# Will this change to a Trainium2 kernel pass its check?

The kernel runs 3 model parts in a row (lintf, moonenc, read2) on the 8 cores of one Trainium2 chip. It is written with Tile and Bass and kept as a source tree under src/, which a build step joins into one file. The check builds it, runs it in the instruction-level simulator with the race detector on, and compares the outputs with a reference. The source before the change passes.

## The change

~~~diff
--- a/src/common/arena.py
+++ b/src/common/arena.py
@@ -5,7 +5,7 @@
     for name, size in sizes:
         ZONES[name] = (at, size)
         at += size
-_lay([("const", 4608), ("turnw", 37440), ("table", 55296), ("read", 13120),
+_lay([("const", 6656), ("turnw", 37440), ("table", 55296), ("read", 13120),
       ("wo", 16384), ("mlp", 16384), ("qkv", 8192), ("x", 12288), ("norm", 12288), ("hid", 6144), ("keep", 28256)])
 END = max(a + n for a, n in ZONES.values())
 class Zone:
--- a/src/common/consts.py
+++ b/src/common/consts.py
@@ -9,7 +9,7 @@
         self.pick = z.put("pick", [P, 176], BF)
         self.ones = z.put("ones", [P, P], BF)
         self.half = z.put("half", [P, 1], F32)
-        self.raw = z.put("raw", [P, 64], BF)
+        self.vec = z.put("vec", [P, 1024], BF)
         self.cols = z.put("cols", [P, 64], F32)
         self.bv = z.put("bv", [P, P], BF)
         self.rows = z.put("rows", [P, 1024], BF)
--- /dev/null
+++ b/src/common/vectors.py
@@ -0,0 +1,13 @@
+from src.common.names import AF
+def turn(pe, c, psum, at, n, width, blocks):
+    src = c.vec[at : at + n, :width].rearrange("v (p j) -> v j p", j=blocks)
+    step = n + n % 2
+    for j in range(blocks):
+        out = psum[: width // blocks, j * step : j * step + n]
+        last = pe.transpose(out, src[:, j, :], c.ident[at : at + n, at : at + n])
+    return last
+def out(act, cols, psum, n, blocks):
+    step = n + n % 2
+    src = psum[:, : blocks * step].rearrange("p (j v) -> p j v", v=step)[:, :, :n]
+    return act.activation(cols.rearrange("p (j v) -> p j v", v=n), src, AF.Copy)
+
--- a/src/lintf/config.py
+++ b/src/lintf/config.py
@@ -6,8 +6,8 @@
 NEXT, LATE_N = 416, 304
 LATE = ((5, "act"), (7, "act"), (6, "act"), (5, "act"), (7, "dve"), (6, "act"), (5, "dve"), (7, "act"), (6, "dve"), (5, "act"), (7, "dve"), (5, "act"))
 LATE_WINDOWS = (range(0, 4), range(4, 12))
-G_A, B_A, B_QK, G_M, B_M, B_UP = 0, 8, 16, 18, 26, 34
-EARLY = 18
-NEG_B, B_ONE = 54, 56
-ROW_O, ROW_D = 0, 32
+G_A, B_A, G_M, B_M = ([4 * j + v for j in range(8)] for v in range(4))
+B_UP = 48
+VEC, VEC_UP = 0, 64
+ROW_O, ROW_D, ROW_QK = 0, 32, 96
 
--- a/src/lintf/loads.py
+++ b/src/lintf/loads.py
@@ -1,8 +1,9 @@
 import concourse.bass as bass
 from src.common.names import P
 from src.lintf import config as C
-def _col(c, ins, name, at, n):
-    return c.raw[:, at : at + n], ins[name].rearrange("(p j) -> p j", p=P)
+def _row(tile, partition, vector, at=0):
+    n = vector.shape[-1]
+    return tile[partition : partition + 1, at : at + n], vector[None, :]
 def own(L, ins, pid):
     rows = ins["x"].rearrange("(i s r) c -> s i r c", s=8, r=16)[bass.ds(pid, 1)]
     return {"l.xo": (L.xo[:], rows.rearrange("s i r c -> (s i) r c"))}
@@ -13,22 +14,18 @@
     out = {f"l.x{i}": (L.x[:, i, :], x[i * P : (i + 1) * P, :]) for i in range(C.TILES)}
     for n, w in (("q", L.wq), ("k", L.wk), ("v", L.wv)):
         out["l.w" + n] = w[:], ins["w_" + n].rearrange(by_dim, j=8)
-    out |= {
-        "l.g_a": _col(c, ins, "g_a", C.G_A, 8),
-        "l.b_a": _col(c, ins, "b_a", C.B_A, 8),
-        "l.b_q": _col(c, ins, "b_q", C.B_QK, 1),
-        "l.b_k": _col(c, ins, "b_k", C.B_QK + 1, 1),
+    for n, name in enumerate(("g_a", "b_a", "g_m", "b_m")):
+        out["l." + name] = _row(c.vec, C.VEC + n, ins[name])
+    return out | {
+        "l.b_q": _row(c.rows, C.ROW_QK, ins["b_q"]),
+        "l.b_k": _row(c.rows, C.ROW_QK, ins["b_k"], P),
         "l.b_v": (c.bv[:], ins["b_v"][:].partition_broadcast(P)),
-    }
-    return out | {
-        "l.b_o": (c.rows[C.ROW_O : C.ROW_O + 1, :], ins["b_o"][None, :]),
+        "l.b_o": _row(c.rows, C.ROW_O, ins["b_o"]),
         "l.wo0": (L.wo[:, :4, :], wo[:, :4, :]),
         "l.wo1": (L.wo[:, 4:, :], wo[:, 4:, :]),
-        "l.g_m": _col(c, ins, "g_m", C.G_M, 8),
-        "l.b_m": _col(c, ins, "b_m", C.B_M, 8),
-        "l.b_mup": _col(c, ins, "b_mup", C.B_UP, 4),
+        "l.b_mup": _row(c.vec, C.VEC_UP, ins["b_mup"]),
         "l.wu": (L.wu[:], ins["w_mup"].rearrange(by_dim, j=8)),
         "l.wd": (L.wd[:], ins["w_mdown"].rearrange(by_dim, j=4)),
-        "l.b_mdown": (c.rows[C.ROW_D : C.ROW_D + 1, :], ins["b_mdown"][None, :]),
+        "l.b_mdown": _row(c.rows, C.ROW_D, ins["b_mdown"]),
     }
 
--- a/src/lintf/merge.py
+++ b/src/lintf/merge.py
@@ -1,13 +1,9 @@
-from src.common import banks, exchange, mm, norm
+from src.common import banks, exchange, mm, norm, vectors
 from src.common.names import AF, OP
 from src.common.stream import RING
 from src.lintf import config as C
+from src.moonenc import config as MC
 from src.order import N
-def vectors(K):
-    pool, c, M = K.pool, K.c, K.lm
-    for n in ("g_m", "b_m", "b_mup"):
-        pool.wait_ge(K.ring[N["l." + n] % RING], 16 * (N["l." + n] // RING + 1))
-    pool.tensor_copy(c.cols[:, C.G_M : C.B_UP + 4], c.raw[:, C.G_M : C.B_UP + 4]).then_inc(M.po3, 1)
 def residual(K):
     pe, L, c = K.pe, K.l, K.c
     pe.wait_ge(K.lm.ac2, 7)
@@ -17,6 +13,16 @@
         at = slice(512 * n, 512 * n + 512)
         pairs = [(c.ident[:96, :96], L.xo[:, at]), (c.ones[0:1, :96], c.rows[C.ROW_O : C.ROW_O + 1, at])]
         mm.chain(pe, banks.bank(K.pairs, n)[:96, :], pairs, stop=False)
+def columns(K):
+    pe, act, c = K.pe, K.act, K.c
+    for n in ("l.b_mup", "m.g_a0", "m.g_m0", "m.g_a1", "m.g_m1"):
+        pe.wait_ge(K.ring[N[n] % RING], 16 * (N[n] // RING + 1))
+    up, gains = banks.half(K.pairs, 6)[:, :8], banks.half(K.pairs, 7)[: MC.KP, :16]
+    vectors.turn(pe, c, up, C.VEC_UP, 1, 512, 4)
+    vectors.turn(pe, c, gains, MC.VEC, 4, MC.D, MC.KB).then_inc(K.vec, 1)
+    act.wait_ge(K.vec, 3)
+    vectors.out(act, c.cols[:, C.B_UP : C.B_UP + 4], up, 1, 4).then_inc(K.vec, 1)
+    vectors.out(act, c.cols[: MC.KP, MC.GAIN : MC.GAIN + 16], gains, 4, MC.KB).then_inc(K.vec, 1)
 def sums(K):
     pe, L, M = K.pe, K.l, K.lm
     pe.wait_ge(M.land_mix, 16)
@@ -39,7 +45,7 @@
     dve.tensor_scalar(mv[:, 1:2], mv[:, 1:2], C.EPS, None, OP.add).then_inc(M.dv3, 1)
     pool.wait_ge(M.dv3, 3)
     norm.inverse(pool, rstd, mv[:, 1:2], K.c.half[:96]).then_inc(M.po3, 1)
-    dve.wait_ge(M.po3, 2)
+    dve.wait_ge(M.po3, 1)
     norm.minus(dve, nmr, mv[:, 0:1], rstd).then_inc(M.dv3, 1)
     norm.center(dve, L.xh2[:, :512], half[0], mv[:, 0:1], rstd).then_inc(M.dv3, 1)
     act.wait_ge(M.dv3, 4)
@@ -56,7 +62,7 @@
     act.wait_ge(M.pe3, 4)
     for j in range(8):
         src = banks.half(K.pairs, 2 + j // 5)[:, (j % 5) * 96 : (j % 5 + 1) * 96].rearrange("p (i r) -> p i r", r=16)
-        gain, bias = c[:, C.G_M + j : C.G_M + j + 1], c[:, C.B_M + j : C.B_M + j + 1]
+        gain, bias = c[:, C.G_M[j] : C.G_M[j] + 1], c[:, C.B_M[j] : C.B_M[j] + 1]
         if j < 5:
             dve.tensor_scalar(L.h2[:, :, j, :], src, gain, bias, OP.mult, OP.add).then_inc(M.dv3, 1)
         else:
--- a/src/lintf/mlp.py
+++ b/src/lintf/mlp.py
@@ -20,6 +20,7 @@
             out = acc[:, k * n * P : (k + 1) * n * P].rearrange("p (i s r) -> p i s r", i=n, r=16)
             last = mm.chain(pe, out, [(L.wu[:, j, :].rearrange("p (c m) -> p m c", m=4)[:, m, :], rows[:, j]) for j in range(8)])
         last.then_inc(M.up, 1)
+        act.wait_ge(K.vec, 5)
         act.wait_ge(M.up, g + 1)
         for k in range(2):
             m = 2 * (g % 2) + k
--- a/src/lintf/norm1.py
+++ b/src/lintf/norm1.py
@@ -1,17 +1,16 @@
-from src.common import banks, mm, norm
+from src.common import banks, mm, norm, vectors
 from src.common.names import AF, OP
 from src.common.stream import RING
 from src.lintf import config as C
 from src.order import N
-def vectors(K):
-    pool, c, M = K.pool, K.c, K.lm
-    for n in ("g_a", "b_a", "b_q", "b_k"):
-        pool.wait_ge(K.ring[N["l." + n] % RING], 16 * (N["l." + n] // RING + 1))
-    pool.tensor_copy(c.cols[:, : C.EARLY], c.raw[:, : C.EARLY]).then_inc(M.po1, 1)
-    pool.wait_ge(M.po1, 4)
-    b = c.cols[:, C.B_QK : C.B_QK + 2]
-    pool.tensor_scalar(c.cols[:, C.NEG_B : C.NEG_B + 2], b, -1.0, None, OP.mult).then_inc(M.po1, 1)
-    pool.tensor_scalar(c.cols[:, C.B_ONE : C.B_ONE + 2], b, 1.0, None, OP.add).then_inc(M.po1, 1)
+def columns(K):
+    pe, act, c = K.pe, K.act, K.c
+    for n in ("g_a", "b_a", "g_m", "b_m"):
+        pe.wait_ge(K.ring[N["l." + n] % RING], 16 * (N["l." + n] // RING + 1))
+    psum = banks.half(K.pairs, 3)
+    vectors.turn(pe, c, psum, C.VEC, 4, C.D, 8).then_inc(K.vec, 1)
+    act.wait_ge(K.vec, 1)
+    vectors.out(act, c.cols[:, :32], psum, 4, 8).then_inc(K.vec, 1)
 def stats(K, i):
     dve, L, M, n = K.dve, K.l, K.lm, N[f"l.x{i}"]
     dve.wait_ge(K.ring[n % RING], 16 * (n // RING + 1))
@@ -27,11 +26,9 @@
         dve.tensor_scalar(var, var, C.EPS, None, OP.add).then_inc(M.dv1, 1)
         pool.wait_ge(M.dv1, 4 * i + 3)
         norm.inverse(pool, rstd, var, K.c.half[:]).then_inc(M.po1, 1)
-        if i == 2:
-            vectors(K)
         if i < 5:
             stats(K, i + 1)
-        dve.wait_ge(M.po1, i + 1 if i < 3 else i + 4)
+        dve.wait_ge(M.po1, i + 1)
         if i < 3:
             norm.minus(dve, L.nmr[:, i : i + 1], mean, rstd).then_inc(M.dv1, 1)
             act.wait_ge(M.dv1, 4 * i + 5)
@@ -56,16 +53,17 @@
 def block(K, g, j):
     c = K.c.cols
     src = banks.half(K.pairs, j // 2)[:, (j % 2) * C.HALF : (j % 2 + 1) * C.HALF]
-    return K.l.hT[:, j, g * C.HALF : (g + 1) * C.HALF], src, c[:, C.G_A + j : C.G_A + j + 1], c[:, C.B_A + j : C.B_A + j + 1]
+    return K.l.hT[:, j, g * C.HALF : (g + 1) * C.HALF], src, c[:, C.G_A[j] : C.G_A[j] + 1], c[:, C.B_A[j] : C.B_A[j] + 1]
 def out_act(K, g, blocks):
     act, M = K.act, K.lm
-    act.wait_ge(M.po1, 4)
+    act.wait_ge(K.vec, 2)
     act.wait_ge(M.pe1, 3 if g == 0 else 9)
     for j in blocks:
         dst, src, gain, bias = block(K, g, j)
         act.activation(dst, src, AF.Identity, scale=gain, bias=bias).then_inc(M.ac1, 1)
 def out_dve(K, g, blocks):
     dve, M = K.dve, K.lm
+    dve.wait_ge(K.vec, 2)
     dve.wait_ge(M.pe1, 9)
     for j in blocks:
         dst, src, gain, bias = block(K, g, j)
--- a/src/lintf/program.py
+++ b/src/lintf/program.py
@@ -17,6 +17,7 @@
     def spin(bank, count):
         warm.spin(K.pe, K.c.ident, banks.bank(K.pairs, bank), count)
     start(K)
+    norm1.columns(K)
     spin(4, 10)
     norm1.rows(K)
     for i in range(3):
@@ -32,7 +33,6 @@
     project.sums(K, 1)
     project.elu_act(K, 1)
     project.elu_dve(K, 1)
-    merge.vectors(K)
     tables(K)
     mix.scores(K, lambda count: spin(6, count))
     mix.masked(K)
@@ -41,6 +41,7 @@
     mix.divided(K)
     mix.turned(K, lambda count: spin(5, count))
     merge.residual(K)
+    merge.columns(K)
     spin(5, 12)
     merge.sums(K)
     spin(5, 10)
--- a/src/lintf/project.py
+++ b/src/lintf/project.py
@@ -15,19 +15,24 @@
     pe, L, M = K.pe, K.l, K.lm
     q, k, v = (banks.bank(K.pairs, b)[:, : C.HALF] for b in BANKS[g])
     at = slice(g * C.HALF, (g + 1) * C.HALF)
+    row = slice(C.ROW_QK, C.ROW_QK + 1)
+    ones = K.c.ones[row, :].unsqueeze(1).to_broadcast([1, 3, P])
     if g == 0:
-        for n in ("wq", "wk", "wv"):
+        for n in ("b_q", "b_k", "wq", "wk", "wv"):
             pe.wait_ge(K.ring[N["l." + n] % RING], 16 * (N["l." + n] // RING + 1))
     steps = [(j, s) for j in range(C.KB) for s in "qkv"] if g == 0 else [(j, s) for s in "qkv" for j in range(C.KB)]
     for j, s in steps:
         start, stop = j == 0, j == C.KB - 1
         if g == 1 and start and s != "q":
             pe.wait_ge(M.dv1, 29 if s == "k" else 30)
+        if start and s != "v":
+            out, at_row = (q, 0) if s == "q" else (k, P)
+            pe.matmul(out.rearrange("p (i t) -> p i t", i=3), K.c.rows[row, at_row : at_row + P], ones, start=True, stop=False)
         if s == "q":
             wait_block(K, g, j)
-            last = pe.matmul(q, L.wq[:, j, :], L.hT[:, j, at], start=start, stop=stop)
+            last = pe.matmul(q, L.wq[:, j, :], L.hT[:, j, at], start=False, stop=stop)
         elif s == "k":
-            last = pe.matmul(k, L.wk[:, j, :], L.hT[:, j, at], start=start, stop=stop)
+            last = pe.matmul(k, L.wk[:, j, :], L.hT[:, j, at], start=False, stop=stop)
         else:
             for i in range(3):
                 tok = slice(g * C.HALF + i * P, g * C.HALF + (i + 1) * P)
@@ -35,14 +40,13 @@
         if stop:
             last.then_inc(M.pe1, 1)
 def elu_act(K, g):
-    act, L, M, c = K.act, K.l, K.lm, K.c.cols
-    act.wait_ge(M.po1, 6)
+    act, L, M = K.act, K.l, K.lm
     for n in range(2):
         act.wait_ge(M.pe1, 4 + n if g == 0 else 10 + n)
         if g == 1:
             act.wait_ge(M.dv1, 29 + n)
         src = banks.bank(K.pairs, BANKS[g][n])[:, : C.HALF]
-        act.activation(L.e[:, n, :], src, AF.Relu, scale=-1.0, bias=c[:, C.NEG_B + n : C.NEG_B + n + 1]).then_inc(M.ac1, 1)
+        act.activation(L.e[:, n, :], src, AF.Relu, scale=-1.0).then_inc(M.ac1, 1)
     for n in range(2):
         act.wait_ge(M.ac1, 12 + 8 * g + n)
         act.activation(L.e[:, n, :], L.e[:, n, :], AF.Exp, scale=-1.0).then_inc(M.ac1, 1)
@@ -52,7 +56,7 @@
     for n, out in enumerate((L.qT, L.kT)):
         dve.wait_ge(M.ac1, 14 + 8 * g + n)
         src = banks.bank(K.pairs, BANKS[g][n])[:, : C.HALF]
-        dve.scalar_tensor_tensor(out[:, at], src, c.cols[:, C.B_ONE + n : C.B_ONE + n + 1], L.e[:, n, :], OP.add, OP.max).then_inc(M.dv1, 1)
+        dve.scalar_tensor_tensor(out[:, at], src, 1.0, L.e[:, n, :], OP.add, OP.max).then_inc(M.dv1, 1)
     dve.wait_ge(M.pe1, 6 if g == 0 else 12)
     if g == 0:
         dve.wait_ge(K.ring[N["l.b_v"] % RING], 16 * (N["l.b_v"] // RING + 1))
--- a/src/moonenc/config.py
+++ b/src/moonenc/config.py
@@ -4,7 +4,7 @@
 SCALE = 0.138675049
 UP = (5, 5, 3)
 ON_ACT = (1, 4)
-GAIN = 38
+GAIN, VEC = 32, 32
 ROW = 64
 PE_A, AC_A, DV_A, PO_A = 5, 5, 12, 1
 PE_B, AC_B, DV_B = 3, 1, 4
--- a/src/moonenc/loads.py
+++ b/src/moonenc/loads.py
@@ -7,13 +7,12 @@
         out["m." + name] = c.turn_raw[:, n, :], rows.rearrange("s i r c -> (s i) r c")
     return out
 def loads(M, c, ins):
-    def gain(name, l, at):
-        return c.raw[: C.KP, at : at + 4], ins[name][l].rearrange("(p b) -> p b", b=4)
     by_dim = "(p b) c -> p b c"
     out = {"m.b_dn": (c.rows[C.ROW : C.ROW + 1, : 2 * C.D], ins["b_down"][:, :].rearrange("l c -> (l c)")[None, :])}
     for l in range(2):
-        for n, at in (("g_a", 0), ("g_m", 4)):
-            out[f"m.{n}{l}"] = gain(n, l, C.GAIN + 8 * l + at)
+        for k, n in enumerate(("g_a", "g_m")):
+            row = C.VEC + 2 * l + k
+            out[f"m.{n}{l}"] = c.vec[row : row + 1, : C.D], ins[n][l : l + 1, :]
         for n in "qkvo":
             out[f"m.w{n}{l}"] = M.w[n][:], ins["w_" + n][l].rearrange(by_dim, b=4)
         out[f"m.up{l}"] = M.up[: C.KP], ins["w_up"][l].rearrange(by_dim, b=4)
--- a/src/moonenc/mlp.py
+++ b/src/moonenc/mlp.py
@@ -26,7 +26,7 @@
     dve.wait_ge(T.dvC, dv0 + 2)
     meanwhile()
     normed.rows(K, M.x[:], T.dvC, T.poC, l * C.PO_C, dv0 + 2)
-    normed.turned(K, M.hM, C.GAIN + 8 * l + 4, 1, T.peC, T.acC, T.dvC, pe0 + 2, l * C.AC_C, dv0 + 2)
+    normed.turned(K, M.hM, C.GAIN + 2 * l + 1, 1, T.peC, T.acC, T.dvC, pe0 + 2, l * C.AC_C, dv0 + 2)
 def hidden(K, l):
     pe, act, M, T = K.pe, K.act, K.m, K.mm
     wait_load(K, f"up{l}")
--- a/src/moonenc/normed.py
+++ b/src/moonenc/normed.py
@@ -27,7 +27,8 @@
         engine.wait_ge(pe, pe0 + n + 1)
         for b in range(2):
             src, dst = bank[: C.KP, b * C.OWN : (b + 1) * C.OWN], out[: C.KP, 2 * n + b, :]
-            g = K.c.cols[: C.KP, gain + 2 * n + b : gain + 2 * n + b + 1]
+            at = gain + 4 * (2 * n + b)
+            g = K.c.cols[: C.KP, at : at + 1]
             if n == 0:
                 K.dve.tensor_scalar(dst, src, g, None, OP.mult).then_inc(mark, 1)
             else:
--- a/src/moonenc/program.py
+++ b/src/moonenc/program.py
@@ -8,7 +8,7 @@
 def prepare(K):
     K.pool.memset(K.m.hM[96:, 3, :], 1.0).then_inc(K.mm.vec, 1)
     for n, t in enumerate((K.m.qT, K.m.kT)):
-        K.pool.wait_ge(K.mm.vec, 4 + n)
+        K.pool.wait_ge(K.mm.vec, 3 + n)
         K.pool.memset(t[:], 0.0).then_inc(K.mm.vec, 1)
 def run(K):
     M, T = K.m, K.mm
@@ -17,7 +17,7 @@
     K.pool.wait_ge(K.lm.sent, 16 * 9)
     K.pool.sem_inc(T.vec, 1)
     for e in (K.pe, K.act, K.dve):
-        e.wait_ge(T.vec, 7)
+        e.wait_ge(T.vec, 6)
     fill.wait_all(K, K.pe, WINDOWS[0].stop)
     for l in range(2):
         K.dve.wait_ge(K.lm.y if l == 0 else T.dvC, 1 if l == 0 else C.DV_C)
@@ -27,7 +27,7 @@
         else:
             fill.window(K, WINDOWS[3])
             spin(4, 5)
-        normed.turned(K, M.hT, C.GAIN + 8 * l, 0, T.peA, T.acA, T.dvA, l * C.PE_A, l * C.AC_A, l * C.DV_A)
+        normed.turned(K, M.hT, C.GAIN + 2 * l, 0, T.peA, T.acA, T.dvA, l * C.PE_A, l * C.AC_A, l * C.DV_A)
         spin(4, 2)
         project.sums(K, l)
         project.turn_by_position(K, l)
--- a/src/moonenc/project.py
+++ b/src/moonenc/project.py
@@ -5,9 +5,8 @@
 from src.order import N
 def tables(K):
     pool, c, M = K.pool, K.c, K.mm
-    for n in ("g_a0", "g_m0", "g_a1", "g_m1", "cos", "sin"):
+    for n in ("cos", "sin"):
         pool.wait_ge(K.ring[N["m." + n] % RING], 16 * (N["m." + n] // RING + 1))
-    pool.tensor_copy(c.cols[: C.KP, C.GAIN : C.GAIN + 16], c.raw[: C.KP, C.GAIN : C.GAIN + 16]).then_inc(M.vec, 1)
     pool.tensor_scalar(c.turn[:, 0], c.turn_raw[:], C.SCALE, None, OP.mult).then_inc(M.vec, 1)
     pool.tensor_copy(c.turn[:, 1], c.turn_raw[:]).then_inc(M.vec, 1)
 def sums(K, l):
@@ -31,7 +30,7 @@
     src = qk[:, :, :, :32].rearrange("p t h (m two) -> p two t h m", two=2)
     dst = M.qkv[:, :, 0:2, :32].rearrange("p h t (m two) -> p two t h m", two=2)
     cos, sin = (K.c.turn[:, :, n, :].unsqueeze(2).to_broadcast([C.OWN, 2, 8, 16]) for n in range(2))
-    dve.wait_ge(T.vec, 3)
+    dve.wait_ge(T.vec, 2)
     dve.wait_ge(T.acA, ac0 + 4)
     for n, (part, table) in enumerate(((0, cos), (1, sin), (1, cos), (0, sin))):
         dve.tensor_tensor(M.tmp[:, n], src[:, part], table, OP.mult).then_inc(T.dvA, 1)
--- a/src/order.py
+++ b/src/order.py
@@ -1,7 +1,7 @@
-EARLY = ("l.g_a", "l.b_a", "l.b_q", "l.b_k")
+EARLY = ("l.g_a", "l.b_a", "l.g_m", "l.b_m")
 FIRST = (
-    "l.x0", "l.x1", "l.x2", "l.x3", "l.x4", "l.x5", "l.wq", "l.wk", "l.wv", "l.b_v",
-    "l.b_o", "l.wo0", "l.wo1", "l.g_m", "l.b_m", "l.b_mup", "l.wu", "l.wd", "l.b_mdown",
+    "l.x0", "l.x1", "l.x2", "l.x3", "l.x4", "l.x5", "l.b_q", "l.b_k", "l.wq", "l.wk", "l.wv", "l.b_v",
+    "l.b_o", "l.wo0", "l.wo1", "l.b_mup", "l.wu", "l.wd", "l.b_mdown",
     "m.g_a0", "m.g_m0", "m.g_a1", "m.g_m1", "m.b_dn",
 )
 OWN = ("l.xo", "m.cos", "m.sin")
--- a/src/schedule.py
+++ b/src/schedule.py
@@ -21,7 +21,7 @@
     nc = tc.nc
     K = SimpleNamespace(tc=tc, nc=nc, pe=nc.tensor, act=nc.scalar, dve=nc.vector, pool=nc.gpsimd, sp=nc.sync)
     K.pairs, K.ring, K.c = banks.place(nc), stream.ring(tc), Consts(nc)
-    K.made, K.end, K.end2, K.gone, K.gone2 = (tc.alloc_semaphore(n) for n in ("made", "end", "end2", "gone", "gone2"))
+    K.made, K.vec, K.end, K.end2, K.gone, K.gone2 = (tc.alloc_semaphore(n) for n in ("made", "vec", "end", "end2", "gone", "gone2"))
     K.l, K.lm = LintfPlan(nc), LintfMarks(tc)
     K.m, K.mm = MoonencPlan(nc, K.l.y), MoonencMarks(tc)
     K.r, K.rm = Read2Plan(nc, K.m.y), Read2Marks(tc)
~~~

## Review

The change moves per-channel vectors from column loads into row loads, with a new semaphore K.vec. First question: which lines across src/ use the consts tiles raw, cols and ident, and which lines increment or wait on po1?

~~~text
$ grep -rnE '\.raw|c\.rows|\.cols|\.ident|c\.ones|po1|po3|K\.vec|K\.made' src
src/schedule.py:24:    K.made, K.end, K.end2, K.gone, K.gone2 = (tc.alloc_semaphore(n) for n in ("made", "end", "end2", "gone", "gone2"))
src/schedule.py:51:    both = [K.c.ident, K.r.h2A, K.r.tab, K.r.tabT, K.r.tab4, *K.pairs]
src/common/consts.py:7:        self.ident = z.put("ident", [P, P], BF)
src/common/consts.py:12:        self.raw = z.put("raw", [P, 64], BF)
src/common/consts.py:13:        self.cols = z.put("cols", [P, 64], F32)
src/common/consts.py:21:        pool.memset(self.ident[:], 0.0).then_inc(made, 1)
src/common/consts.py:23:        pool.affine_select(out=self.ident[:], in_=self.ident[:], compare_op=OP.not_equal, fill=1.0, base=0, pattern=[[-1, P]], channel_multiplier=1).then_inc(made, 1)
src/common/consts.py:31:            nc.vector.tensor_reduce(self.pick[:, 80 : 80 + ROWS], self.ident[:].rearrange("p (s r) -> p r s", r=ROWS), AX.X, OP.add).then_inc(made, 1)
src/moonenc/mlp.py:16:    mm.turn(pe, K.c.ident, [(out[: C.KP, b * C.OWN : (b + 1) * C.OWN], x[:, b, :]) for b in range(4)]).then_inc(T.peC, 1)
src/moonenc/mlp.py:20:    warm.spin(pe, K.c.ident, banks.bank(K.pairs, 6), 1)
src/moonenc/mlp.py:34:    warm.spin(pe, K.c.ident, banks.bank(K.pairs, 6), 2)
src/moonenc/mlp.py:57:    mm.chain(pe, acc, [(K.c.ones[row, : C.OWN], K.c.rows[row, l * C.D : (l + 1) * C.D])], stop=False)
src/moonenc/project.py:10:    pool.tensor_copy(c.cols[: C.KP, C.GAIN : C.GAIN + 16], c.raw[: C.KP, C.GAIN : C.GAIN + 16]).then_inc(M.vec, 1)
src/moonenc/normed.py:24:        mm.turn(K.pe, K.c.ident, pairs).then_inc(pe, 1)
src/moonenc/normed.py:30:            g = K.c.cols[: C.KP, gain + 2 * n + b : gain + 2 * n + b + 1]
src/moonenc/loads.py:11:        return c.raw[: C.KP, at : at + 4], ins[name][l].rearrange("(p b) -> p b", b=4)
src/moonenc/loads.py:13:    out = {"m.b_dn": (c.rows[C.ROW : C.ROW + 1, : 2 * C.D], ins["b_down"][:, :].rearrange("l c -> (l c)")[None, :])}
src/moonenc/attend.py:10:        mm.turn(pe, K.c.ident, [(out[:, i * P : (i + 1) * P], x[:, 3 * n + i, 52:104]) for i in range(3)]).then_inc(T.peB, 1)
src/moonenc/attend.py:11:    mm.turn(pe, K.c.ident, [(q[:, i * P : (i + 1) * P], x[:, i, 0:52]) for i in range(6)]).then_inc(T.peB, 1)
src/moonenc/attend.py:51:    mm.turn(pe, K.c.ident, [(out[:, t * P : (t + 1) * P], pr[:, t * P : (t + 1) * P]) for t in range(6)]).then_inc(T.tn, 1)
src/moonenc/attend.py:81:        warm.spin(K.pe, K.c.ident, banks.bank(K.pairs, 7), count)
src/moonenc/program.py:16:        warm.spin(K.pe, K.c.ident, banks.bank(K.pairs, bank), count)
src/read2/readout.py:9:    mm.turn(pe, K.c.ident, [(a[:, n * P : (n + 1) * P], x[:, n * P : (n + 1) * P]) for n in range(2)]).then_inc(T.pe, 1)
src/read2/readout.py:11:    mm.turn(pe, K.c.ident, [(b[:, n * P : (n + 1) * P], x[:, (n + 2) * P : (n + 3) * P]) for n in range(2)] + last).then_inc(T.pe, 1)
src/read2/readout.py:33:    out = R.nm if g == 0 else R.raw
src/read2/readout.py:37:        dve.tensor_tensor(R.nm[:, g : g + 1], R.raw[:, g : g + 1], R.nm[:, g - 1 : g], OP.min).then_inc(T.mx, 1)
src/read2/readout.py:53:    mm.turn(pe, K.c.ident, [(out[:, v * P : (v + 1) * P], R.pr[:, g % 2, v * P : (v + 1) * P]) for v in range(C.TILES)]).then_inc(T.tn, 1)
src/read2/mlp.py:39:        mm.turn(pe, K.c.ident, [(turned[n][:, b * 128 : (b + 1) * 128], x[:, 3 * n + b, :]) for b in range(3)]).then_inc(T.pe, 1)
src/read2/mlp.py:61:    mm.turn(pe, K.c.ident, [(out[:, m * 128 : (m + 1) * 128], hid[:, m, :]) for m in range(2)]).then_inc(T.pe, 1)
src/read2/mlp.py:81:    pe, one, cut = K.pe, K.c.ident[: C.OWN, : C.OWN], C.WIDE - C.HALF
src/read2/plan.py:40:        self.raw = z.put("raw", [P, 8], F32)
src/read2/fill.py:20:        mm.turn(pe, K.c.ident, pairs).then_inc(K.rm.fp, 1)
src/read2/program.py:6:        warm.spin(K.pe, K.c.ident, banks.bank(K.pairs, bank), count)
src/read2/combine.py:20:    one = K.c.ident[: C.OWN, : C.OWN]
src/lintf/norm1.py:10:    pool.tensor_copy(c.cols[:, : C.EARLY], c.raw[:, : C.EARLY]).then_inc(M.po1, 1)
src/lintf/norm1.py:11:    pool.wait_ge(M.po1, 4)
src/lintf/norm1.py:12:    b = c.cols[:, C.B_QK : C.B_QK + 2]
src/lintf/norm1.py:13:    pool.tensor_scalar(c.cols[:, C.NEG_B : C.NEG_B + 2], b, -1.0, None, OP.mult).then_inc(M.po1, 1)
src/lintf/norm1.py:14:    pool.tensor_scalar(c.cols[:, C.B_ONE : C.B_ONE + 2], b, 1.0, None, OP.add).then_inc(M.po1, 1)
src/lintf/norm1.py:29:        norm.inverse(pool, rstd, var, K.c.half[:]).then_inc(M.po1, 1)
(68 lines in all)
~~~

The list was cut at 40 of 68 lines, so it did not show every user; it did show po1 increments and one po1 wait in src/lintf/norm1.py, line 11, which the change deletes, and consts.py holding ident, raw and cols. Next question: in src/common/consts.py, what is the order and size of the const tiles, and how is the ident write ordered against its readers?

~~~text
$ cat -n src/common/consts.py | sed -n '1,60p'
1	from concourse.masks import make_identity
2	from src.common.arena import Zone
3	from src.common.names import AX, BF, F32, OP, P, ROWS
4	class Consts:
5	    def __init__(self, nc):
6	        z = Zone(nc, "const", "c")
7	        self.ident = z.put("ident", [P, P], BF)
8	        self.mask = z.put("mask", [P, P], BF)
9	        self.pick = z.put("pick", [P, 176], BF)
10	        self.ones = z.put("ones", [P, P], BF)
11	        self.half = z.put("half", [P, 1], F32)
12	        self.raw = z.put("raw", [P, 64], BF)
13	        self.cols = z.put("cols", [P, 64], F32)
14	        self.bv = z.put("bv", [P, P], BF)
15	        self.rows = z.put("rows", [P, 1024], BF)
16	        self.turn_raw = z.put("turn_raw", [96, 2, 16], BF)
17	        self.turn = z.put("turn", [96, 2, 2, 16], F32)
18	    def make(self, pool, made):
19	        pool.memset(self.ones[:], 1.0)
20	        pool.memset(self.half[:], -0.5).then_inc(made, 1)
21	        pool.memset(self.ident[:], 0.0).then_inc(made, 1)
22	        pool.wait_ge(made, 2)
23	        pool.affine_select(out=self.ident[:], in_=self.ident[:], compare_op=OP.not_equal, fill=1.0, base=0, pattern=[[-1, P]], channel_multiplier=1).then_inc(made, 1)
24	        pool.memset(self.mask[:], 1.0).then_inc(made, 1)
25	        pool.wait_ge(made, 4)
26	        pool.affine_select(out=self.mask[:], in_=self.mask[:], compare_op=OP.is_ge, fill=0.0, base=0, pattern=[[1, P]], channel_multiplier=-1).then_inc(made, 1)
27	        pool.memset(self.pick[:], 0.0).then_inc(made, 1)
28	    def picker(self, nc, made):
29	        nc.vector.wait_ge(made, 6)
30	        with nc.allow_low_precision("a sum of zeros and a single one is exact"):
31	            nc.vector.tensor_reduce(self.pick[:, 80 : 80 + ROWS], self.ident[:].rearrange("p (s r) -> p r s", r=ROWS), AX.X, OP.add).then_inc(made, 1)
~~~

Lines 7 to 17 give the const tiles: with raw (128 bytes) replaced by vec (2048 bytes) they sum to 6052 bytes before alignment, under 6656; ident is written in two steps with made reaching 3 at line 23 at the earliest. Hazards so far: SBUF size, the half that the new transposes use, and the order of the bias matmul in project.sums. Question: what guards the PSUM halves in src/lintf/norm1.py?

~~~text
$ cat -n src/lintf/norm1.py | sed -n '1,80p'
1	from src.common import banks, mm, norm
2	from src.common.names import AF, OP
3	from src.common.stream import RING
4	from src.lintf import config as C
5	from src.order import N
6	def vectors(K):
7	    pool, c, M = K.pool, K.c, K.lm
8	    for n in ("g_a", "b_a", "b_q", "b_k"):
9	        pool.wait_ge(K.ring[N["l." + n] % RING], 16 * (N["l." + n] // RING + 1))
10	    pool.tensor_copy(c.cols[:, : C.EARLY], c.raw[:, : C.EARLY]).then_inc(M.po1, 1)
11	    pool.wait_ge(M.po1, 4)
12	    b = c.cols[:, C.B_QK : C.B_QK + 2]
13	    pool.tensor_scalar(c.cols[:, C.NEG_B : C.NEG_B + 2], b, -1.0, None, OP.mult).then_inc(M.po1, 1)
14	    pool.tensor_scalar(c.cols[:, C.B_ONE : C.B_ONE + 2], b, 1.0, None, OP.add).then_inc(M.po1, 1)
15	def stats(K, i):
16	    dve, L, M, n = K.dve, K.l, K.lm, N[f"l.x{i}"]
17	    dve.wait_ge(K.ring[n % RING], 16 * (n // RING + 1))
18	    norm.moments(dve, L.st[:, i % 2], L.x[:, i, :], C.D).then_inc(M.dv1, 1)
19	def rows(K):
20	    dve, pool, act, L, M = K.dve, K.pool, K.act, K.l, K.lm
21	    stats(K, 0)
22	    for i in range(C.TILES):
23	        mv, mean, var, rstd = L.mv[:, i], L.mv[:, i, 0:1], L.mv[:, i, 1:2], L.rstd[:, i : i + 1]
24	        dve.wait_ge(M.dv1, max(4 * i, 1))
25	        dve.bn_aggr(mv, L.st[:, i % 2]).then_inc(M.dv1, 1)
26	        dve.wait_ge(M.dv1, 4 * i + 2)
27	        dve.tensor_scalar(var, var, C.EPS, None, OP.add).then_inc(M.dv1, 1)
28	        pool.wait_ge(M.dv1, 4 * i + 3)
29	        norm.inverse(pool, rstd, var, K.c.half[:]).then_inc(M.po1, 1)
30	        if i == 2:
31	            vectors(K)
32	        if i < 5:
33	            stats(K, i + 1)
34	        dve.wait_ge(M.po1, i + 1 if i < 3 else i + 4)
35	        if i < 3:
36	            norm.minus(dve, L.nmr[:, i : i + 1], mean, rstd).then_inc(M.dv1, 1)
37	            act.wait_ge(M.dv1, 4 * i + 5)
38	            norm.center_act(act, L.xh[:, i, :], L.x[:, i, :], L.nmr[:, i : i + 1], rstd).then_inc(M.ac1, 1)
39	        else:
40	            dve.wait_ge(M.pe1, i - 2)
41	            norm.center(dve, L.xh[:, i % 3, :], L.x[:, i, :], mean, rstd).then_inc(M.dv1, 1)
42	def turns(K, tiles):
43	    pe, L, M = K.pe, K.l, K.lm
44	    for i in tiles:
45	        if i < 3:
46	            pe.wait_ge(M.ac1, i + 1)
47	        else:
48	            pe.wait_ge(M.dv1, min(4 * i + 5, 24))
49	        x = L.xh[:, i % 3, :].rearrange("p (c j) -> p j c", j=8)
50	        for b in range(4):
51	            if i == 3:
52	                pe.wait_ge(M.ac1, 2 * b + 5)
53	            out = banks.half(K.pairs, b)[:, :768].rearrange("p (j i c) -> p j i c", j=2, i=3)
54	            last = mm.turn(pe, K.c.ident, [(out[:, j, i % 3, :], x[:, 2 * b + j, :]) for j in range(2)])
55	        last.then_inc(M.pe1, 1)
56	def block(K, g, j):
57	    c = K.c.cols
58	    src = banks.half(K.pairs, j // 2)[:, (j % 2) * C.HALF : (j % 2 + 1) * C.HALF]
59	    return K.l.hT[:, j, g * C.HALF : (g + 1) * C.HALF], src, c[:, C.G_A + j : C.G_A + j + 1], c[:, C.B_A + j : C.B_A + j + 1]
60	def out_act(K, g, blocks):
61	    act, M = K.act, K.lm
62	    act.wait_ge(M.po1, 4)
63	    act.wait_ge(M.pe1, 3 if g == 0 else 9)
64	    for j in blocks:
65	        dst, src, gain, bias = block(K, g, j)
66	        act.activation(dst, src, AF.Identity, scale=gain, bias=bias).then_inc(M.ac1, 1)
67	def out_dve(K, g, blocks):
68	    dve, M = K.dve, K.lm
69	    dve.wait_ge(M.pe1, 9)
70	    for j in blocks:
71	        dst, src, gain, bias = block(K, g, j)
72	        dve.tensor_scalar(dst, src, gain, bias, OP.mult, OP.add).then_inc(M.dv1, 1)
~~~

In the changed sums of src/lintf/project.py the bias matmul stands before wait_block. Question: which waits did the first matmul into each of the q, k and v banks have in both groups, and what does wait_block wait for?

~~~text
$ cat -n src/lintf/project.py | sed -n '1,80p'
1	from src.common import banks
2	from src.common.names import AF, OP, P
3	from src.common.stream import RING
4	from src.lintf import config as C
5	from src.order import N
6	BANKS = ((4, 5, 6), (7, 4, 5))
7	def wait_block(K, g, j):
8	    if g == 0:
9	        K.pe.wait_ge(K.lm.ac1, 4 + j)
10	    elif j < 4:
11	        K.pe.wait_ge(K.lm.ac1, 16 + j)
12	    else:
13	        K.pe.wait_ge(K.lm.dv1, 21 + j)
14	def sums(K, g):
15	    pe, L, M = K.pe, K.l, K.lm
16	    q, k, v = (banks.bank(K.pairs, b)[:, : C.HALF] for b in BANKS[g])
17	    at = slice(g * C.HALF, (g + 1) * C.HALF)
18	    if g == 0:
19	        for n in ("wq", "wk", "wv"):
20	            pe.wait_ge(K.ring[N["l." + n] % RING], 16 * (N["l." + n] // RING + 1))
21	    steps = [(j, s) for j in range(C.KB) for s in "qkv"] if g == 0 else [(j, s) for s in "qkv" for j in range(C.KB)]
22	    for j, s in steps:
23	        start, stop = j == 0, j == C.KB - 1
24	        if g == 1 and start and s != "q":
25	            pe.wait_ge(M.dv1, 29 if s == "k" else 30)
26	        if s == "q":
27	            wait_block(K, g, j)
28	            last = pe.matmul(q, L.wq[:, j, :], L.hT[:, j, at], start=start, stop=stop)
29	        elif s == "k":
30	            last = pe.matmul(k, L.wk[:, j, :], L.hT[:, j, at], start=start, stop=stop)
31	        else:
32	            for i in range(3):
33	                tok = slice(g * C.HALF + i * P, g * C.HALF + (i + 1) * P)
34	                last = pe.matmul(v[:, i * P : (i + 1) * P], L.hT[:, j, tok], L.wv[:, j, :], start=start and i == 0, stop=stop, skip_group_check=True)
35	        if stop:
36	            last.then_inc(M.pe1, 1)
37	def elu_act(K, g):
38	    act, L, M, c = K.act, K.l, K.lm, K.c.cols
39	    act.wait_ge(M.po1, 6)
40	    for n in range(2):
41	        act.wait_ge(M.pe1, 4 + n if g == 0 else 10 + n)
42	        if g == 1:
43	            act.wait_ge(M.dv1, 29 + n)
44	        src = banks.bank(K.pairs, BANKS[g][n])[:, : C.HALF]
45	        act.activation(L.e[:, n, :], src, AF.Relu, scale=-1.0, bias=c[:, C.NEG_B + n : C.NEG_B + n + 1]).then_inc(M.ac1, 1)
46	    for n in range(2):
47	        act.wait_ge(M.ac1, 12 + 8 * g + n)
48	        act.activation(L.e[:, n, :], L.e[:, n, :], AF.Exp, scale=-1.0).then_inc(M.ac1, 1)
49	def elu_dve(K, g):
50	    dve, L, M, c = K.dve, K.l, K.lm, K.c
51	    at = slice(g * C.HALF, (g + 1) * C.HALF)
52	    for n, out in enumerate((L.qT, L.kT)):
53	        dve.wait_ge(M.ac1, 14 + 8 * g + n)
54	        src = banks.bank(K.pairs, BANKS[g][n])[:, : C.HALF]
55	        dve.scalar_tensor_tensor(out[:, at], src, c.cols[:, C.B_ONE + n : C.B_ONE + n + 1], L.e[:, n, :], OP.add, OP.max).then_inc(M.dv1, 1)
56	    dve.wait_ge(M.pe1, 6 if g == 0 else 12)
57	    if g == 0:
58	        dve.wait_ge(K.ring[N["l.b_v"] % RING], 16 * (N["l.b_v"] // RING + 1))
59	    src = banks.bank(K.pairs, BANKS[g][2])[:, : C.HALF].rearrange("p (i h e) -> p i h e", i=3, h=2)
60	    for h in range(2):
61	        bias = c.bv[:, 64 * h : 64 * h + 64].unsqueeze(1).to_broadcast([P, 3, 64])
62	        last = dve.tensor_tensor(L.va[:, 3 * g : 3 * g + 3, h, 0:64], src[:, :, h, :], bias, OP.add)
63	    last.then_inc(M.dv1, 1)
~~~

Bank 7 for q in group 1 had no wait beyond wait_block, and line 41 stays behind pe1; po1 now gives six increments from line 29, and act finishes the copy from half 3 ahead of ac1 in act's order. Question: how does src/common/stream.py guard the ring counts?

~~~text
$ grep -rnE '.*' src/common/stream.py
1:RING = 16
2:def ring(tc):
3:    return [tc.alloc_semaphore(f"load{k}") for k in range(RING)]
4:def run(queue, K, names, numbers, loads):
5:    for name in names:
6:        if not isinstance(name, str):
7:            marks, semaphore, count = name
8:            queue.wait_ge(getattr(getattr(K, marks), semaphore), count)
9:            continue
10:        n = numbers[name]
11:        if n >= RING:
12:            queue.wait_ge(K.ring[n % RING], 16 * (n // RING))
13:        queue.dma_start(*loads[name]).then_inc(K.ring[n % RING], 16)
~~~

Question: in which order does src/lintf/program.py call the parts, and does start wait for ident before the new transposes?

~~~text
$ cat -n src/lintf/program.py | sed -n '1,70p'
1	from src.common import banks, exchange, warm
2	from src.common.names import AF
3	from src.lintf import merge, mix, mlp, norm1, project
4	from src.moonenc import program as moonenc
5	from src.moonenc.project import tables
6	from src.read2 import fill
7	from src.read2.config import WINDOWS
8	def start(K):
9	    K.c.make(K.pool, K.made)
10	    K.pool.memset(K.l.va[:], 1.0).then_inc(K.made, 1)
11	    K.pool.memset(K.l.state[:], 0.0).then_inc(K.made, 1)
12	    exchange.credit(K.pool, K.lm.ready, K.lm.sent)
13	    K.c.picker(K.nc, K.made)
14	    for e in (K.pe, K.act, K.dve):
15	        e.wait_ge(K.made, 9)
16	def run(K):
17	    def spin(bank, count):
18	        warm.spin(K.pe, K.c.ident, banks.bank(K.pairs, bank), count)
19	    start(K)
20	    spin(4, 10)
21	    norm1.rows(K)
22	    for i in range(3):
23	        norm1.turns(K, [i])
24	        spin(7, 4 - i // 2)
25	    norm1.out_act(K, 0, range(8))
26	    project.sums(K, 0)
27	    project.elu_act(K, 0)
28	    norm1.turns(K, range(3, 6))
29	    norm1.out_act(K, 1, range(4))
30	    norm1.out_dve(K, 1, range(4, 8))
31	    project.elu_dve(K, 0)
32	    project.sums(K, 1)
33	    project.elu_act(K, 1)
34	    project.elu_dve(K, 1)
35	    merge.vectors(K)
36	    tables(K)
37	    mix.scores(K, lambda count: spin(6, count))
38	    mix.masked(K)
39	    mix.states(K)
40	    mix.outputs(K, lambda count: spin(5, count))
41	    mix.divided(K)
42	    mix.turned(K, lambda count: spin(5, count))
43	    merge.residual(K)
44	    spin(5, 12)
45	    merge.sums(K)
46	    spin(5, 10)
47	    merge.normed(K)
48	    merge.turned(K)
49	    merge.spread(K)
50	    moonenc.prepare(K)
51	    K.act.preload_act_table(AF.Gelu_apprx_tanh)
52	    spin(5, 18)
53	    mlp.up(K, 0)
54	    mlp.up(K, 1)
55	    for i in (0, 1):
56	        mlp.down(K, i)
57	    mlp.send(K, 0)
58	    mlp.up(K, 2)
59	    for i in (2, 3):
60	        mlp.down(K, i)
61	    mlp.send(K, 1)
62	    for i in (4, 5):
63	        mlp.down(K, i)
64	        mlp.send(K, i - 2)
65	    K.act.preload_act_table(AF.Exp)
66	    mlp.bias(K)
67	    mlp.total(K, 0)
68	    fill.window(K, WINDOWS[0])
69	    spin(4, 4)
70	    for p in (1, 2, 3):
~~~

src/common/stream.py lines 11 to 13 make load n wait until load n-16 has landed, so a ring count names one load; src/lintf/program.py lines 14 and 15 hold pe, act and dve until made reaches 9, so ident is ready. Question: in src/order.py, which marks gate g_m, b_m, b_q, b_k, b_mup and the m. gains that pe now waits for?

~~~text
$ cat -n src/order.py | sed -n '1,60p'
1	EARLY = ("l.g_a", "l.b_a", "l.b_q", "l.b_k")
2	FIRST = (
3	    "l.x0", "l.x1", "l.x2", "l.x3", "l.x4", "l.x5", "l.wq", "l.wk", "l.wv", "l.b_v",
4	    "l.b_o", "l.wo0", "l.wo1", "l.g_m", "l.b_m", "l.b_mup", "l.wu", "l.wd", "l.b_mdown",
5	    "m.g_a0", "m.g_m0", "m.g_a1", "m.g_m1", "m.b_dn",
6	)
7	OWN = ("l.xo", "m.cos", "m.sin")
8	REST = (
9	    "m.wq0", "m.wk0", "m.wv0", "m.wo0",
10	    ("lm", "land_mix", 16), "m.up0", "m.b_up0", ("lm", "land_h2", 16), "m.dn0", "r.tab0", ("lm", "land_p3", 16), "r.tab1",
11	    ("mm", "land_qkv0", 16), "r.tab2", ("lm", "sent", 16 * 11), "m.dn1",
12	    ("mm", "land_mix0", 16), "m.wq1", "m.wk1", "m.wv1", "r.tab3", ("mm", "peC", 2), "m.wo1", ("mm", "peC", 7), "m.up1", "m.b_up1",
13	    ("mm", "land_qkv1", 16), "r.tab4", "r.tab5", "r.gate", "r.up", "r.wd", "r.g_m", "r.g_out",
14	)
15	N = {name: n for n, name in enumerate(EARLY + FIRST + OWN + tuple(x for x in REST if isinstance(x, str)))}
~~~

Question: what does src/common hold for the bank and half views?

~~~text
$ grep -rnE . src/common/banks.py
1:from src.common.names import BF, F32, P
2:def place(nc):
3:    return [nc.alloc_psum_tensor(f"pair{k}", [P, 2, 512], F32) for k in range(4)]
4:def bank(pairs, k):
5:    return pairs[k // 2][:, k % 2, :]
6:def half(pairs, k):
7:    return pairs[k // 2][:, k % 2, :].bitcast(BF)
~~~

After the change FIRST in src/order.py, free of marks, holds b_q, b_k, b_mup and the m. gains, numbered 10, 11, 19 and 23 to 26, and g_m and b_m stand in EARLY as 2 and 3; halves are single banks viewed as BF. Open hazards: banks 6 and 7 in merge.columns, matmul operands at partition 96, and the arena growing by 2048 bytes. Question: does a line under lib/concourse forbid partition 96 or set the SBUF size?

~~~text
$ grep -rnE '\[0, 32, 64|\(0, 32, 64|\{0, 32, 64|0/32/64|def base_partition|base_partition.*(96|assert)|(sbuf|SBUF)[A-Za-z_]*(size|SIZE|bytes|BYTES|usable|capacity)[A-Za-z_]* *[=:(]|KiB' lib/concourse
(library or docs, not printed)
~~~

Of those 48 lines, 40 were shown: lib/concourse/isa_rust.pyi line 40 names a usable end without a value, and no shown line settles partition 96. Open still: SBUF size, partition 96, banks 6 and 7. Question: do the pages in docs/ state the usable bytes of a partition, and the start partitions a matmul operand may take?

~~~text
$ grep -rnE 'usable|[Bb]ytes (per|a|of a|in a) partition|(base|start|first)[ -]partition|32, 64|64,? (and|or) 96|partition 96|SBUF.*(192|207|208)|row group|quadrant' docs
(library or docs, not printed)
~~~

docs/trainium-docs/engines/01-tensor-engine.md line 431 names 0, 32, 64 and 96 as the starts from which the tile position is derived, so row 96 is likely legal, and line 433 warns of two row tiles that write the same bank and quadrant without an order between them; the limit of SBUF was not shown, but a table in docs/trainium-docs/memories/01-sbuf.md was named. Question: which usable size per partition does that page give for trn2?

~~~text
$ grep -rnE '192|208|207|2[01][0-9],?[0-9]{3}|196,?608|carveout|DynamicDMAScratch' docs/trainium-docs/memories/01-sbuf.md
(library or docs, not printed)
~~~

That page gives 224 KiB less 16 KiB and less 97 and 32 bytes: 212863 bytes. The zone sizes in the diff sum to 212448 with const at 6656, 415 below it, the start of the arena unread. Question: in src/lintf/mix.py, who reads banks 6 and 7 before the transposes of merge.columns, and which waits put pe behind those readers?

~~~text
$ cat -n src/lintf/mix.py | sed -n '1,80p'
1	from src.common import banks, exchange, mm
2	from src.common.names import AF, OP, P
3	from src.lintf import config as C
4	def scores(K, spin):
5	    pe, L, M = K.pe, K.l, K.lm
6	    pe.wait_ge(M.dv1, 33)
7	    for b, tiles in ((0, range(4)), (2, range(4, 6))):
8	        for i in tiles:
9	            tok = slice(i * P, (i + 1) * P)
10	            at = (i - tiles[0]) * P
11	            for h in range(2):
12	                rows = slice(64 * h, 64 * h + 64)
13	                out = banks.bank(K.pairs, b + h)[:, at : at + P]
14	                m = pe.matmul(out, L.kT[rows, tok], L.qT[rows, tok], start=True, stop=True, skip_group_check=True)
15	                if i == tiles[-1]:
16	                    m.then_inc(M.pe2, 1)
17	    out = banks.half(K.pairs, 4)
18	    mm.turn(pe, K.c.ident, [(out[:, c * P : (c + 1) * P], L.kT[:, c * P : (c + 1) * P]) for c in range(5)]).then_inc(M.pe2, 1)
19	    spin(3)
20	def masked(K):
21	    dve, L, M = K.dve, K.l, K.lm
22	    for n, (h, first, tiles) in enumerate(((0, 0, 4), (1, 0, 4), (0, 4, 2), (1, 4, 2))):
23	        dve.wait_ge(M.pe2, n + 1)
24	        src = banks.bank(K.pairs, n)[:, : tiles * P].rearrange("p (i t) -> p i t", t=P)
25	        mask = K.c.mask[:].unsqueeze(1).to_broadcast([P, tiles, P])
26	        dve.tensor_tensor(L.A[:, h, first : first + tiles, :], src, mask, OP.mult).then_inc(M.dv2, 1)
27	def states(K):
28	    pe, act, L, M = K.pe, K.act, K.l, K.lm
29	    act.wait_ge(M.pe2, 5)
30	    act.activation(L.ktok[:].rearrange("p c e -> p (c e)"), banks.half(K.pairs, 4)[:, : 5 * P], AF.Copy).then_inc(M.ac2, 1)
31	    pe.wait_ge(M.ac2, 1)
32	    pe.wait_ge(M.dv1, 34)
33	    for n, (bank, slots) in enumerate(((5, range(3)), (6, range(3, 5)))):
34	        for s in slots:
35	            out = banks.bank(K.pairs, bank)[:, (s - slots[0]) * 130 : (s - slots[0] + 1) * 130]
36	            last = mm.chain(pe, out, [(L.ktok[:, c, :], L.va[:, c].rearrange("p h e -> p (h e)")) for c in range(s + 1)])
37	        last.then_inc(M.pe2, 1)
38	        act.wait_ge(M.pe2, 6 + n)
39	        src = banks.bank(K.pairs, bank)[:, : len(slots) * 130].rearrange("p (s e) -> p s e", e=130)
40	        for h in range(2):
41	            rows, cols = slice(64 * h, 64 * h + 64), slice(65 * h, 65 * h + 65)
42	            act.activation(L.state[rows, slots[0] : slots[-1] + 1, cols], src[rows, :, cols], AF.Copy).then_inc(M.ac2, 1)
43	def outputs(K, spin):
44	    pe, L, M = K.pe, K.l, K.lm
45	    for g in range(2):
46	        pe.wait_ge(M.dv2, 2 + 2 * g)
47	        for i in range(3 * g, 3 * g + 3):
48	            tok = slice(i * P, (i + 1) * P)
49	            out = banks.bank(K.pairs, 7 if g == 0 else 4)[:, (i % 3) * 130 : (i % 3 + 1) * 130]
50	            if i in (1, 4):
51	                pe.wait_ge(M.ac2, 3 if i == 1 else 5)
52	            for h in range(2):
53	                last = mm.chain(pe, out[:, 65 * h : 65 * h + 65], [(L.A[:, h, i, :], L.va[:, i, h, :])], start=h == 0, stop=i == 0)
54	            if i:
55	                last = mm.chain(pe, out, [(L.qT[:, tok], L.state[:, i - 1, :])], start=False)
56	        last.then_inc(M.pe2, 1)
57	    spin(2)
58	def divided(K):
59	    dve, L, M = K.dve, K.l, K.lm
60	    for g in range(2):
61	        dve.wait_ge(M.pe2, 8 + g)
62	        tiles = slice(3 * g, 3 * g + 3)
63	        out = banks.bank(K.pairs, 7 if g == 0 else 4)[:, :390].rearrange("p (i h e) -> p i h e", i=3, h=2)
64	        den = L.den[:, tiles, :]
65	        dve.tensor_scalar(den, out[:, :, :, 64], 1e-6, None, OP.add).then_inc(M.dv2, 1)
66	        dve.wait_ge(M.dv2, 5 + 3 * g)
67	        dve.reciprocal(den, den).then_inc(M.dv2, 1)
68	        dve.wait_ge(M.dv2, 6 + 3 * g)
69	        mix = L.mix[:, tiles, :].rearrange("p i (h e) -> p i h e", h=2)
70	        dve.tensor_tensor(mix, out[:, :, :, 0:64], den.unsqueeze(3).to_broadcast([P, 3, 2, 64]), OP.mult).then_inc(M.dv2, 1)
71	def turned(K, spin):
72	    pe, act, pool, L, M = K.pe, K.act, K.pool, K.l, K.lm
73	    for g in range(2):
74	        pe.wait_ge(M.dv2, 7 + 3 * g)
75	        out = banks.half(K.pairs, g)
76	        mm.turn(pe, K.c.ident, [(out[:, n * P : (n + 1) * P], L.mix[:, 3 * g + n, :]) for n in range(3)]).then_inc(M.pe2, 1)
77	        spin(2)
78	        act.wait_ge(M.pe2, 10 + g)
79	        dst = L.mixT[:, :, 3 * g : 3 * g + 3, :].rearrange("p s i r -> p i s r")
80	        act.activation(dst, out[:, : 3 * P].rearrange("p (i s r) -> p i s r", i=3, r=16), AF.Copy).then_inc(M.ac2, 1)
~~~

src/lintf/mix.py showed act reading bank 6 (ac2 reaches 5 at line 42, 7 at line 80) and dve reading bank 7 (dv2 is 7 at line 70); pe waits for dv2 7 at line 74 and ac2 7 in residual, both ahead of merge.columns. No read hazard fires; arena start, later writers of banks 6 and 7 and the issuing queues stay unread.

## Verdict

1. The change loads vectors as rows in vec and rows, transposes those in vec on pe, copies the results to cols on act, and adds the q and k biases by matmul.
2. Memory: zone sizes sum to 212448; the SBUF page gives 212863. The start of the arena was not read, so this is likely closed.
3. K.vec: pe makes 1 and 3, act makes 2, 4 and 5. act and dve wait for 2, mlp.up for 5; pe reaches 3 after waiting on ac1, which act raises after 2.
4. Bank 3: act copies ahead of its center_act, and turns waits for ac1 (norm1.py 38, 46). Ident is covered by made 9 (program.py 15).
5. Banks 6 and 7: readers end at ac2 5 and dv2 7; pe waits at mix.py 74 and in residual. Later writers in lintf/mlp.py were not read; they likely depend on act work after the copies.
6. Bias matmul: bank 7 held spins by pe; bank 4 keeps the wait for dv1 29. Row 96 is likely a legal start.
7. Loads: FIRST has no marks, and stream.py 12 orders ring counts. The issuing queues were not read.
8. Counts: po1 is i + 1; T.vec is 2 + 1 + 2 + 1 = 6. po3 falls by one, other users unread.
9. The largest risk is step 5, weighed as open but likely ordered. The result is likely a pass.

Forecast: passes.

## The check

~~~text
tile_stack_lintf_moonenc_read2.py: 41 modules, 1643 lines
Relative error of output 0 in the simulator: 3.094e-03
Relative error of output 1 in the simulator: 3.569e-03
Relative error of output 2 in the simulator: 8.937e-03
1 passed
~~~

## What the pass rests on

The check passed with relative errors of at most 8.937e-03, and in the changed columns of src/lintf/merge.py the wait of act for K.vec at 3 is the line that puts both copies behind the pe transposes into banks 6 and 7. Question: does taking away that one wait make the check report a race between pe and act?

Without it act goes on after the copy of mixT at src/lintf/mix.py line 80, which raises ac2 to 7, while pe still waits for that count in residual. Both banks hold older sums written at mix.py lines 36, 53 and 55, so the reads are likely of written bytes, and the pe writes and act reads have no order left.

~~~diff
--- a/src/lintf/merge.py
+++ b/src/lintf/merge.py
@@ -20,7 +20,6 @@
     up, gains = banks.half(K.pairs, 6)[:, :8], banks.half(K.pairs, 7)[: MC.KP, :16]
     vectors.turn(pe, c, up, C.VEC_UP, 1, 512, 4)
     vectors.turn(pe, c, gains, MC.VEC, 4, MC.D, MC.KB).then_inc(K.vec, 1)
-    act.wait_ge(K.vec, 3)
     vectors.out(act, c.cols[:, C.B_UP : C.B_UP + 4], up, 1, 4).then_inc(K.vec, 1)
     vectors.out(act, c.cols[: MC.KP, MC.GAIN : MC.GAIN + 16], gains, 4, MC.KB).then_inc(K.vec, 1)
 def sums(K):
~~~

Likely a data race: RaceCondition between the pe transposes and the act copies in bank 6 or 7 (pair3), from src/common/vectors.py; no SemaphoreRace should come, since the wait at 5 needs all five increments of K.vec.

~~~text
tile_stack_lintf_moonenc_read2.py: 41 modules, 1642 lines
E   concourse.bass_interp.WorkerFailure: Worker process crashed during simulation: 1 (exit code 1), 2 (exit code 1), 3 (exit code 1), 4 (exit code 1), 5 (exit code 1), 6 (exit code 1), 7 (exit code 1), 8 (exit code 1)
E   Worker 1 raised bass_rust.NonfiniteError: pair3 has 6 nan elements, 1.171875%
E   caused by RuntimeError: in instruction I-798: OpDebugInfo(OpDebugInfoData { op_name: None, tensorizer_id: None, filename: Some("tile_stack_lintf_moonenc_read2.py"), lineno: Some(431), bass_funcname: Some("common_vectors__out"), kernel_name: Some("test_tile_stack_lintf_moonenc_read2:timed_kernel"), 
E   (The other workers' errors are in this exception's `raised`, and on stderr.)
1 failed
~~~

## Why

In `columns` of `src/lintf/merge.py`, pe transposes vectors into banks 6 and 7 and raises `K.vec` to 3; act waits for 3 before copying the results into `c.cols`. The changed kernel passed; with that one wait removed, the run failed and lists all eight workers as crashed. This bears out that wait alone: the runs do not isolate the other waits, bank 3, the arena or the bias matmuls.

The try slipped in expecting RaceCondition. Worker 1 raised NonfiniteError in `common_vectors__out`: six NaN in `pair3`. Likely act read older F32 sums through the BF view of `banks.half`.

In these runs, act's copies of pe transposes held behind a count raised after those transposes, as at `src/lintf/mix.py` lines 76 to 80, and failed where the wait at 3 was removed.

Read before the verdict: src/common/consts.py:1-60, src/lintf/norm1.py:1-80, src/lintf/project.py:1-80, src/lintf/program.py:1-70, src/order.py:1-60, src/lintf/mix.py:1-80.
